# Will this change to a Trainium2 kernel pass its check?

The kernel runs 3 model parts in a row (unet, mamba780, pythia1b) on the 8 cores of one Trainium2 chip. It is written with Tile and Bass and kept as a source tree under src/, which a build step joins into one file. The check builds it, runs it in the instruction-level simulator with the race detector on, and compares the outputs with a reference. The source before the change passes.

## The change

~~~diff
--- a/src/mamba/ssd.py
+++ b/src/mamba/ssd.py
@@ -4,7 +4,7 @@
 from src.mamba import proj
 from src.mamba.config import ORDER
 LANE = {2: 3, 0: 4, 1: 2}
-INSIDE, BEFORE, DECAY, TURNED = (0, 5, 0), (3, None, 3), (None, (1, 2), (1, 2)), (4, 4, 7)
+INSIDE, BEFORE, DECAY, TURNED = (0, 5, 0), (3, None, 2), (None, (1, 2), (1, 2)), (4, 4, 7)
 def wide(col):
     return col.unsqueeze(2).to_broadcast([128, 6, 64])
 def heads(ap):
@@ -29,6 +29,17 @@
     g.tensor_tensor(heads(m["vdt"][:, b]), heads(m["vT"][:, b]), wide(m["dt"][:, b]), ALU.mult).then_inc(s.pool)
     proj.skip(kit, b, slice(0, 384), 0, 6)
     return n._replace(pool=n.pool + 2)
+def decays(kit, n, i):
+    s, b = kit.s, ORDER[i]
+    kit.nc.tensor.wait_ge(s.act, n.act)
+    kit.nc.tensor.wait_ge(s.dve, n.dve)
+    proj.decays(kit, DECAY[i], b)
+    kit.nc.scalar.wait_ge(s.dve, n.dve)
+    proj.fades(kit, n, b, (1, 2), DECAY[i])
+    return n._replace(pe=n.pe + 2, act=n.act + 6)
+def links(kit, n, i, act):
+    proj.links(kit, ORDER[i], i % 2, act - 6)
+    return n._replace(dve=n.dve + 6)
 def quadratic(kit, n, i, values_at, links_at):
     nc, m, s = kit.nc, kit.m, kit.s
     pe, b = nc.tensor, ORDER[i]
@@ -42,11 +53,12 @@
     mm.then_inc(s.pe)
     if b:
         pe.matmul(kit.ps[BEFORE[i]][:, 0:384], m["uS"][:, 4, 128 * b : 128 * b + 128], m["H"][:, b - 1], start=True, stop=True).then_inc(s.pe)
-def gated(kit, n, i, groups):
+    return n._replace(pe=n.pe + (2 if b else 1))
+def gated(kit, n, i, group):
     v, m, s = kit.nc.vector, kit.m, kit.s
     b = ORDER[i]
     inside = kit.ps[INSIDE[i]][:, 0:384]
-    v.wait_ge(s.pe, groups[-1])
+    v.wait_ge(s.pe, group)
     if b:
         v.tensor_tensor(heads(m["t1"]), heads(kit.ps[BEFORE[i]][:, 0:384]), wide(m["elr"][:, b]), ALU.mult).then_inc(s.dve)
         v.wait_ge(s.dve, n.dve + 1)
@@ -56,24 +68,13 @@
     else:
         v.tensor_tensor(m["yb"], inside, m["sz"][:, b], ALU.mult).then_inc(s.dve)
     return n._replace(dve=n.dve + (3 if b else 1))
-def chunk(kit, n, i, values_at):
+def turned(kit, n, i, gated_at):
     nc, m, s = kit.nc, kit.m, kit.s
     pe, v, g, b = nc.tensor, nc.vector, nc.gpsimd, ORDER[i]
-    if i:
-        pe.wait_ge(s.act, n.act)
-        pe.wait_ge(s.dve, n.dve)
-        proj.decays(kit, DECAY[i], b)
-        kit.nc.scalar.wait_ge(s.dve, n.dve)
-        proj.fades(kit, n, b, (1, 2), DECAY[i])
-        proj.links(kit, b, i % 2, n.act)
-        n = n._replace(pe=n.pe + 2, act=n.act + 6, dve=n.dve + 6)
-    quadratic(kit, n, i, values_at, n.dve)
-    groups = [n.pe + 1, n.pe + 2] if b else [n.pe + 1]
-    n = gated(kit, n, i, groups)._replace(pe=groups[-1])
     ys = m["ys"][:, i]
-    nc.scalar.wait_ge(s.dve, n.dve)
+    nc.scalar.wait_ge(s.dve, gated_at)
     nc.scalar.activation(m["t1"], m["yb"], ACT.Square, accum_out=ys[:, 384:386].bitcast(F32)).then_inc(s.act)
-    pe.wait_ge(s.dve, n.dve)
+    pe.wait_ge(s.dve, gated_at)
     ps = kit.psb(TURNED[i])
     for k in range(3):
         mm = pe.transpose(ps[:, 128 * k : 128 * k + 128], m["yb"][:, k::3], m["identb"])
@@ -87,4 +88,11 @@
     g.wait_ge(s.dve, n.dve + 3)
     exchange.send(kit, LANE[b], m[f"Y{b}"].bitcast(F32), ys[:, 0:386].bitcast(F32))
     return n._replace(pe=n.pe + 1, act=n.act + 1, dve=n.dve + 3, sent=n.sent + 16)
+def chunk(kit, n, i, values_at):
+    if i:
+        n = decays(kit, n, i)
+        n = links(kit, n, i, n.act)
+    n = quadratic(kit, n, i, values_at, n.dve)
+    n = gated(kit, n, i, n.pe)
+    return turned(kit, n, i, n.dve)
 
--- a/src/pythia/attn.py
+++ b/src/pythia/attn.py
@@ -58,10 +58,10 @@
         mm = pe.matmul(kit.ps[6][0:32, 256:257], m["prod"][:, e], m["onesf"][:, 0:1], start=e == 0, stop=e == 1)
     mm.then_inc(s.pe)
     return n._replace(pe=n.pe + 1)
-def turn(kit, n):
+def turn(kit, n, scored):
     nc, m, s = kit.nc, kit.m, kit.s
     v = nc.vector
-    v.wait_ge(s.pe, n.pe)
+    v.wait_ge(s.pe, scored)
     v.tensor_copy(m["s32"][:, FIRST:], kit.ps[5][:, FIRST:32]).then_inc(s.dve)
     nc.tensor.wait_ge(s.dve, n.dve + 1)
     nc.tensor.transpose(kit.ps[6][0:32, 0:128], m["s32"], m["identf"]).then_inc(s.pe)
@@ -72,7 +72,7 @@
 def softmax(kit, n):
     nc, m, s = kit.nc, kit.m, kit.s
     v, sx, p = nc.vector, m["sx"], m["pr"][:, 0:129]
-    v.wait_ge(s.dve, n.dve)
+    v.wait_ge(s.dve, n.dve - 1)
     v.tensor_reduce(sx[:, 0:1], m["sall"][:, 0:129], AX.X, ALU.max, negate=True).then_inc(s.dve)
     v.wait_ge(s.dve, n.dve + 1)
     v.tensor_scalar_mul(sx[:, 1:2], sx[:, 0:1], 0.0625).then_inc(s.dve)
--- a/src/pythia/block.py
+++ b/src/pythia/block.py
@@ -1,17 +1,26 @@
 from src.mamba import out, ssd
 from src.pythia import attn, ffn, final, norm
 def project(kit, n):
-    ready = n.dve + 24
-    n = norm.run(kit, n)
+    ready, decayed = n.dve + 24, []
+    def decays(kit, n):
+        decayed.append(ssd.decays(kit, n, 2))
+        return decayed[0]
+    n = norm.run(kit, n, decays)
+    n = ssd.links(kit, n, 2, decayed[0].act)
     n = attn.project(kit, n, ready)
     return ffn.up(kit, n, ready + 16), n
 def attend(kit, n, qkv, values):
     up = n
+    n = ssd.quadratic(kit, n, 2, values, qkv.dve)
+    inside = n.pe
     n = attn.combine(kit, n, qkv.act, qkv.dve)
     combined = n.dve
-    n = ssd.chunk(kit, n, 2, values)
+    n = ssd.gated(kit, n, 2, inside)
+    gated = n.dve
     n = attn.scores(kit, n, combined)
-    n = attn.turn(kit, n)
+    scored = n.pe
+    n = ssd.turned(kit, n, 2, gated)
+    n = attn.turn(kit, n, scored)
     n = ffn.hidden(kit, n, up.act, up.dve)
     hid = n.act - 1
     n = attn.softmax(kit, n)
@@ -19,8 +28,8 @@
     ffn.down(kit, hid)
     n = attn.weighted(kit, n)
     n = attn.values(kit, n, n.dve)
-    mixed = n.dve
+    n = ffn.attended(kit, n, n.dve)
+    n = final.send(kit, n)
     n = out.run(kit, n, 1, 0)
-    n = ffn.attended(kit, n, mixed)
-    return final.run(kit, n)
+    return final.finish(kit, n)
 
--- a/src/pythia/final.py
+++ b/src/pythia/final.py
@@ -1,12 +1,15 @@
 from src.common import exchange
 from src.common.kit import ALU
 from src.pythia.config import FIRST
-def run(kit, n):
-    nc, m, s = kit.nc, kit.m, kit.s
-    v, pe, g = nc.vector, nc.tensor, nc.gpsimd
+def send(kit, n):
+    g, m, s = kit.nc.gpsimd, kit.m, kit.s
     g.wait_ge(s.credit[0], 48)
     g.wait_ge(s.dve, n.dve)
     exchange.send(kit, 0, m["GP"], m["part"].rearrange("p c t -> p (c t)"))
+    return n._replace(sent=n.sent + 16)
+def finish(kit, n):
+    nc, m, s = kit.nc, kit.m, kit.s
+    v, pe = nc.vector, nc.tensor
     ps = kit.ps[5][:, 0:384].rearrange("p (c t) -> p c t", c=16)
     for lo, hi in ((0, 12), (12, 16)):
         pe.matmul(ps[:, lo:hi], m["identb"], m["xs"][:, lo % 12 : lo % 12 + hi - lo, FIRST:], start=lo == 0, stop=False)
@@ -25,5 +28,5 @@
     v.tensor_copy(m["orow"][:, 0:1024], kit.psb(6)[0:24]).then_inc(s.dve)
     nc.scalar.wait_ge(s.pe, n.pe + 3)
     nc.scalar.copy(m["orow"][:, 1024:2048], kit.psb(0)[0:24]).then_inc(s.act)
-    return n._replace(pe=n.pe + 3, act=n.act + 1, dve=n.dve + 2, sent=n.sent + 16)
+    return n._replace(pe=n.pe + 3, act=n.act + 1, dve=n.dve + 2)
 
--- a/src/pythia/norm.py
+++ b/src/pythia/norm.py
@@ -1,4 +1,5 @@
 from src.common import params
+from src.common import pe as pe_warm
 from src.common.kit import ALU
 from src.pythia.config import BA, BD, BM, BO, EPS, GA, GM
 from src.pythia.weights import PARAM_LOADS
@@ -14,7 +15,7 @@
     nc.vector.wait_ge(s.dve, n.dve + 1)
     nc.vector.tensor_tensor(m["bsum"], m["pp"][:, BO : BO + 16], m["pp"][:, BD : BD + 16], ALU.add).then_inc(s.dve)
     return n._replace(pe=n.pe + 1, dve=n.dve + 2)
-def run(kit, n):
+def run(kit, n, between):
     nc, m, s = kit.nc, kit.m, kit.s
     v, pe = nc.vector, nc.tensor
     x, st = m["Z2"].rearrange("p r c -> p (r c)")[R], m["lst"][R]
@@ -28,6 +29,7 @@
     mm.then_inc(s.pe)
     nc.scalar.wait_ge(s.pe, n.pe + 1)
     nc.scalar.copy(m["xs"], raw.rearrange("p (t k) -> p t k", k=32)).then_inc(s.act)
+    then = between(kit, n._replace(pe=n.pe + 1, act=n.act + 1))
     for i in range(3):
         v.bn_stats(st[:, 6 * i : 6 * i + 6], x[:, 512 * i : 512 * i + 512]).then_inc(s.dve)
     v.wait_ge(s.dve, n.dve + 1)
@@ -45,10 +47,11 @@
             pe.wait_ge(s.pool, n.pool + 1)
         else:
             pe.wait_ge(s.dve, n.dve + 5)
+        pe_warm.warm(kit, 5, 6)
         mm = pe.matmul(rows[:, i], st[:, col : col + 1].to_broadcast([32, 128]), m["identf"][R, R], start=True, stop=True)
     mm.then_inc(s.pe)
     v.wait_ge(s.act, n.act + 1)
-    v.wait_ge(s.pe, n.pe + 2)
+    v.wait_ge(s.pe, then.pe + 1)
     v.tensor_tensor(m["xh"], m["xs"], rows[:, 0:1].to_broadcast([128, 12, 32]), ALU.subtract).then_inc(s.dve)
     v.wait_ge(s.dve, n.dve + 7)
     v.tensor_tensor(m["xh"], m["xh"], rows[:, 1:2].to_broadcast([128, 12, 32]), ALU.mult).then_inc(s.dve)
@@ -57,5 +60,6 @@
         for t in range(16):
             g, b = (m["pp"][:, i + t : i + t + 1] for i in (gain, shift))
             v.tensor_scalar(m[name][:, t], m["xh"][:, t % 12], g, b, ALU.mult, ALU.add).then_inc(s.dve)
-    return n._replace(pe=n.pe + 2, act=n.act + 1, dve=n.dve + 40, pool=n.pool + 1)
+    pe_warm.warm(kit, 5, 8)
+    return then._replace(pe=then.pe + 1, dve=n.dve + 40, pool=n.pool + 1)
 
--- a/src/unet/weights.py
+++ b/src/unet/weights.py
@@ -1,16 +1,20 @@
 from concourse import bass
 from src.common import stream
 from src.unet.config import C1, C2, HEAD_PARAMS, PARAMS, ROWS, WK, WQ, WV, X
+def row(kit, name):
+    vec = kit.ins["unet_" + name]
+    return vec if len(vec.shape) == 2 else vec.unsqueeze(0)
 def begin(kit):
-    nc, m, ins, q = kit.nc, kit.m, kit.ins, kit.nc.scalar
-    stream.issue(kit, X, [(m["xo"], ins["unet_x"].rearrange("(b p) c -> p b c", p=128))])
-    row = lambda name: ins["unet_" + name] if len(ins["unet_" + name].shape) == 2 else ins["unet_" + name].unsqueeze(0)
+    m = kit.m
+    stream.issue(kit, X, [(m["xo"], kit.ins["unet_x"].rearrange("(b p) c -> p b c", p=128))])
     for i, name in enumerate(PARAMS):
-        q.dma_start(out=m["urow"][i : i + 1], in_=row(name)).then_inc(kit.s.par[0], 16)
+        kit.nc.scalar.dma_start(out=m["urow"][i : i + 1], in_=row(kit, name)).then_inc(kit.s.par[0], 16)
+def biases(kit):
+    q, m = kit.nc.sync, kit.m
     for name, dst, i in ROWS:
-        q.dma_start(out=m[dst][i : i + 1], in_=row(name)).then_inc(kit.s.par[1], 16)
+        q.dma_start(out=m[dst][i : i + 1], in_=row(kit, name)).then_inc(kit.s.par[1], 16)
     for i, name in enumerate(HEAD_PARAMS):
-        vec = ins["unet_" + name].rearrange("(t k) -> t k", k=128)
+        vec = kit.ins["unet_" + name].rearrange("(t k) -> t k", k=128)
         q.dma_start(out=m["hrow"][10 * i : 10 * i + 10], in_=vec).then_inc(kit.s.par[1], 16)
 def conv(kit, name, at):
     dst, loads = kit.m[name], []
@@ -22,6 +26,7 @@
 def convs(kit):
     begin(kit)
     conv(kit, "c1", C1)
+    biases(kit)
     for lane in range(3):
         stream.hold(kit, kit.s.recv[lane], 32)
     conv(kit, "c2", C2)
~~~

## Review

The diff splits ssd.chunk into parts, moves BEFORE[2] from PSUM bank 3 to bank 2, and weakens the softmax wait in src/pythia/attn.py to n.dve - 1. The attn.py hunks are the natural start: which tiles, banks and semaphore counts do combine, scores, turn and softmax use, and which writes stand behind the weakened wait?

~~~text
$ cat -n src/pythia/attn.py | sed -n '1,80p'
1	from src.common.kit import ACT, ALU, AX
2	from src.pythia.config import FIRST, QKV, V
3	from src.pythia.weights import PARAM_LOADS
4	def project(kit, n, ready):
5	    nc, m, s = kit.nc, kit.m, kit.s
6	    v, pe = nc.vector, nc.tensor
7	    halves = ((kit.ps[5], 0, 512), (kit.ps[6][:, 0:256], 512, 768))
8	    for load in range(QKV, QKV + 3):
9	        pe.wait_ge(s.ring[load % 8], 16 * (load // 8 + 1))
10	    pe.wait_ge(s.par[4], 16 * PARAM_LOADS)
11	    for t in range(16):
12	        pe.wait_ge(s.dve, ready - 15 + t)
13	        g = slice(32 * (t % 4), 32 * (t % 4) + 32)
14	        for ps, a, b in halves:
15	            pe.matmul(ps[g], m["hA"][:, t], m["pqkv"][:, t, a:b], start=t < 4, stop=t >= 12 and t % 4 != 0)
16	    for ps, a, b in halves:
17	        mm = pe.matmul(ps[0:32], m["ones"][0:1, 0:32], m["brow"][:, a:b], start=False, stop=True)
18	    mm.then_inc(s.pe)
19	    qk = kit.ps[5].rearrange("p (i e) -> p i e", i=2)
20	    lo, hi = qk[:, :, 0:32], qk[:, :, 32:64]
21	    cos, sin = (m["cs"][:, i : i + 1].to_broadcast([128, 2, 32]) for i in range(2))
22	    v.wait_ge(s.pe, n.pe + 1)
23	    for i, (a, b) in enumerate(((lo, cos), (hi, sin), (hi, cos), (lo, sin))):
24	        v.tensor_tensor(m["rt"][:, i], a, b, ALU.mult).then_inc(s.dve)
25	    v.tensor_copy(m["qkvp"][:, 0:2, 64:256], qk[:, :, 64:256]).then_inc(s.dve)
26	    v.wait_ge(s.dve, n.dve + 4)
27	    v.tensor_tensor(m["qkvp"][:, 0:2, 0:32], m["rt"][:, 0], m["rt"][:, 1], ALU.subtract).then_inc(s.dve)
28	    v.tensor_tensor(m["qkvp"][:, 0:2, 32:64], m["rt"][:, 2], m["rt"][:, 3], ALU.add).then_inc(s.dve)
29	    nc.scalar.wait_ge(s.pe, n.pe + 1)
30	    nc.scalar.copy(m["qkvp"][:, 2], kit.ps[6][:, 0:256]).then_inc(s.act)
31	    return n._replace(pe=n.pe + 1, act=n.act + 1, dve=n.dve + 7)
32	def combine(kit, n, act, dve):
33	    nc, m, s = kit.nc, kit.m, kit.s
34	    v = nc.vector
35	    flat, ps = m["qkvp"].rearrange("p k e -> p (k e)"), kit.ps[4][:, 0:192]
36	    nc.tensor.wait_ge(s.act, act)
37	    nc.tensor.wait_ge(s.dve, dve)
38	    for i in range(6):
39	        mm = nc.tensor.matmul(ps[:, 32 * i : 32 * i + 32], flat[:, 128 * i : 128 * i + 128], m["sel4b"], start=True, stop=True)
40	    mm.then_inc(s.pe)
41	    v.wait_ge(s.pe, n.pe + 1)
42	    v.tensor_copy(m["qT"], ps[:, 0:64].rearrange("p (e t) -> p e t", e=2)).then_inc(s.dve)
43	    v.tensor_copy(m["qkvT"].rearrange("p k t -> p (k t)"), ps).then_inc(s.dve)
44	    v.memset(m["s32"], 0.0).then_inc(s.dve)
45	    v.wait_ge(s.dve, n.dve + 2)
46	    v.tensor_tensor(m["prod"], m["qkvT"][:, 0:2], m["qkvT"][:, 2:4], ALU.mult).then_inc(s.dve)
47	    return n._replace(pe=n.pe + 1, dve=n.dve + 4)
48	def scores(kit, n, dve):
49	    nc, m, s = kit.nc, kit.m, kit.s
50	    pe, out = nc.tensor, kit.ps[5][:, 0:32]
51	    pe.wait_ge(s.dve, dve - 3)
52	    for b in range(24):
53	        t = FIRST + b
54	        for e in range(2):
55	            pe.matmul(out[:, t : t + 1], m["KT"][:, b, e], m["qT"][:, e, t : t + 1], start=e == 0, stop=e == 1)
56	    pe.wait_ge(s.dve, dve)
57	    for e in range(2):
58	        mm = pe.matmul(kit.ps[6][0:32, 256:257], m["prod"][:, e], m["onesf"][:, 0:1], start=e == 0, stop=e == 1)
59	    mm.then_inc(s.pe)
60	    return n._replace(pe=n.pe + 1)
61	def turn(kit, n):
62	    nc, m, s = kit.nc, kit.m, kit.s
63	    v = nc.vector
64	    v.wait_ge(s.pe, n.pe)
65	    v.tensor_copy(m["s32"][:, FIRST:], kit.ps[5][:, FIRST:32]).then_inc(s.dve)
66	    nc.tensor.wait_ge(s.dve, n.dve + 1)
67	    nc.tensor.transpose(kit.ps[6][0:32, 0:128], m["s32"], m["identf"]).then_inc(s.pe)
68	    v.wait_ge(s.pe, n.pe + 1)
69	    v.tensor_copy(m["sall"][:, 0:128], kit.ps[6][0:32, 0:128]).then_inc(s.dve)
70	    v.tensor_copy(m["sall"][:, 128:129], kit.ps[6][0:32, 256:257]).then_inc(s.dve)
71	    return n._replace(pe=n.pe + 1, dve=n.dve + 3)
72	def softmax(kit, n):
73	    nc, m, s = kit.nc, kit.m, kit.s
74	    v, sx, p = nc.vector, m["sx"], m["pr"][:, 0:129]
75	    v.wait_ge(s.dve, n.dve)
76	    v.tensor_reduce(sx[:, 0:1], m["sall"][:, 0:129], AX.X, ALU.max, negate=True).then_inc(s.dve)
77	    v.wait_ge(s.dve, n.dve + 1)
78	    v.tensor_scalar_mul(sx[:, 1:2], sx[:, 0:1], 0.0625).then_inc(s.dve)
79	    nc.scalar.wait_ge(s.dve, n.dve + 2)
80	    nc.scalar.activation(p, m["sall"][:, 0:129], ACT.Exp, bias=sx[:, 1:2], scale=0.0625, accum_out=sx[:, 2:3]).then_inc(s.act)
~~~

Lines 69-70 write sall as the last two DVE steps of turn; block.py places ffn.hidden between turn and softmax, so n.dve - 1 covers sall only if hidden adds a DVE step. How many steps does hidden in src/pythia/ffn.py add, and which banks does up hold?

~~~text
$ cat -n src/pythia/ffn.py | sed -n '1,60p'
1	from src.common.kit import ACT, ALU
2	from src.pythia.config import BU, DOWN, FIRST, OUT, UP
3	BANKS = (1, 2, 3, 7)
4	def up(kit, n, ready):
5	    nc, m, s = kit.nc, kit.m, kit.s
6	    pe = nc.tensor
7	    for load in range(UP, UP + 4):
8	        pe.wait_ge(s.ring[load % 8], 16 * (load // 8 + 1))
9	    for t in range(16):
10	        pe.wait_ge(s.dve, ready - 15 + t)
11	        g = slice(32 * (t % 4), 32 * (t % 4) + 32)
12	        for i in range(2):
13	            mm = pe.matmul(kit.ps[(3, 7)[i]][g], m["hM"][:, t], m["pup"][:, t, 512 * i : 512 * i + 512], start=t < 4, stop=t >= 12)
14	    mm.then_inc(s.pe)
15	    nc.vector.wait_ge(s.pe, n.pe + 1)
16	    nc.vector.tensor_copy(m["upS"][:, 0:512], kit.ps[3]).then_inc(s.dve)
17	    nc.scalar.wait_ge(s.pe, n.pe + 1)
18	    nc.scalar.copy(m["upS"][:, 512:1024], kit.ps[7]).then_inc(s.act)
19	    return n._replace(pe=n.pe + 1, act=n.act + 1, dve=n.dve + 1)
20	def hidden(kit, n, act, dve):
21	    nc, m, s = kit.nc, kit.m, kit.s
22	    ps = kit.ps[1][:, 0:256]
23	    nc.tensor.wait_ge(s.act, act)
24	    nc.tensor.wait_ge(s.dve, dve)
25	    for k in range(8):
26	        mm = nc.tensor.matmul(ps[:, 32 * k : 32 * k + 32], m["upS"][:, 128 * k : 128 * k + 128], m["sel4b"], start=True, stop=True)
27	    mm.then_inc(s.pe)
28	    bias = m["pp"][:, BU : BU + 8].unsqueeze(2).to_broadcast([128, 8, 32])
29	    nc.vector.wait_ge(s.pe, n.pe + 1)
30	    nc.vector.tensor_tensor(m["pre"], ps.rearrange("p (k t) -> p k t", k=8), bias, ALU.add).then_inc(s.dve)
31	    nc.scalar.wait_ge(s.dve, n.dve + 1)
32	    nc.scalar.activation(m["hid"], m["pre"], ACT.Gelu_apprx_tanh).then_inc(s.act)
33	    nc.scalar.activation(m["sx"][:, 4:5], m["mhalf"][0:32], ACT.Exp).then_inc(s.act)
34	    return n._replace(pe=n.pe + 1, act=n.act + 2, dve=n.dve + 1)
35	def product(kit, i, lhs, rhs, last):
36	    g = slice(32 * (i % 4), 32 * (i % 4) + 32)
37	    for k, bank in enumerate(BANKS):
38	        mm = kit.nc.tensor.matmul(kit.ps[bank][g], lhs, rhs[:, 512 * k : 512 * k + 512], start=i < 4, stop=last)
39	    return mm
40	def down(kit, act):
41	    pe, m, s = kit.nc.tensor, kit.m, kit.s
42	    for load in range(DOWN, DOWN + 4):
43	        pe.wait_ge(s.ring[load % 8], 16 * (load // 8 + 1))
44	    pe.wait_ge(s.act, act)
45	    rows = [m[name][:, k] for name, count in (("pdA", 2), ("pdB", 1), ("pdC", 2), ("pdD", 3)) for k in range(count)]
46	    for k in range(8):
47	        product(kit, k, m["hid"][:, k], rows[k], k in (6, 7))
48	def attended(kit, n, dve):
49	    nc, m, s = kit.nc, kit.m, kit.s
50	    pe = nc.tensor
51	    pe.wait_ge(s.ring[OUT % 8], 16 * (OUT // 8 + 1))
52	    pe.wait_ge(s.dve, dve)
53	    for e in range(2):
54	        mm = product(kit, 8 + e, m["mixT"][:, e], m["pwo"][:, e], True)
55	    mm.then_inc(s.pe)
56	    for k, bank in enumerate(BANKS):
57	        out = m["dsb"][:, 512 * k : 512 * k + 512]
58	        engine = (nc.vector, nc.scalar)[k % 2]
59	        engine.wait_ge(s.pe, n.pe + 1)
60	        (nc.scalar.copy(out, kit.ps[bank]).then_inc(s.act) if k % 2 else nc.vector.tensor_copy(out, kit.ps[bank]).then_inc(s.dve))
~~~

Line 30 is the DVE step of hidden and line 34 counts it, so n.dve - 1 reaches the sall copies of turn. Line 18 lets ScalarE read bank 7 into upS, and TURNED[2] in the diff is 7: a further hazard is a transpose into bank 7 before that read. Which waits stand before the quadratic matmuls and the transposes in src/mamba/ssd.py?

~~~text
$ cat -n src/mamba/ssd.py | sed -n '1,80p'
1	from src.common import exchange
2	from src.common.arena import F32
3	from src.common.kit import ACT, ALU
4	from src.mamba import proj
5	from src.mamba.config import ORDER
6	LANE = {2: 3, 0: 4, 1: 2}
7	INSIDE, BEFORE, DECAY, TURNED = (0, 5, 0), (3, None, 3), (None, (1, 2), (1, 2)), (4, 4, 7)
8	def wide(col):
9	    return col.unsqueeze(2).to_broadcast([128, 6, 64])
10	def heads(ap):
11	    return ap.rearrange("p (h e) -> p h e", h=6)
12	def states(kit, n):
13	    nc, m, s = kit.nc, kit.m, kit.s
14	    v = nc.vector
15	    nc.tensor.wait_ge(s.act, n.act)
16	    nc.tensor.wait_ge(s.dve, n.dve)
17	    for b in range(2):
18	        mm = nc.tensor.matmul(kit.ps[6 + b][:, 0:384], m["pn"][:, b], m["vde"][:, b], start=True, stop=True)
19	    mm.then_inc(s.pe)
20	    v.wait_ge(s.pe, n.pe + 1)
21	    v.tensor_tensor(heads(m["t1"]), heads(kit.ps[6][:, 0:384]), wide(m["ec"][:, 1]), ALU.mult).then_inc(s.dve)
22	    v.wait_ge(s.dve, n.dve + 1)
23	    v.tensor_tensor(m["H"][:, 1], m["t1"], kit.ps[7][:, 0:384], ALU.add).then_inc(s.dve)
24	    nc.scalar.wait_ge(s.dve, n.dve + 1)
25	    nc.scalar.copy(m["H"][:, 0], kit.ps[6][:, 0:384]).then_inc(s.act)
26	    return n._replace(pe=n.pe + 1, act=n.act + 1, dve=n.dve + 2)
27	def values(kit, n, b):
28	    g, m, s = kit.nc.gpsimd, kit.m, kit.s
29	    g.tensor_tensor(heads(m["vdt"][:, b]), heads(m["vT"][:, b]), wide(m["dt"][:, b]), ALU.mult).then_inc(s.pool)
30	    proj.skip(kit, b, slice(0, 384), 0, 6)
31	    return n._replace(pool=n.pool + 2)
32	def quadratic(kit, n, i, values_at, links_at):
33	    nc, m, s = kit.nc, kit.m, kit.s
34	    pe, b = nc.tensor, ORDER[i]
35	    inside = kit.ps[INSIDE[i]][:, 0:384]
36	    pe.wait_ge(s.pool, values_at)
37	    pe.wait_ge(s.dve, links_at)
38	    pe.matmul(inside, m["identb"], m["vs"][:, b], start=True, stop=False)
39	    for h in range(6):
40	        part = slice(64 * h, 64 * h + 64)
41	        mm = pe.matmul(inside[:, part], m["lk"][:, i % 2, h], m["vdt"][:, b, part], start=False, stop=h == 5)
42	    mm.then_inc(s.pe)
43	    if b:
44	        pe.matmul(kit.ps[BEFORE[i]][:, 0:384], m["uS"][:, 4, 128 * b : 128 * b + 128], m["H"][:, b - 1], start=True, stop=True).then_inc(s.pe)
45	def gated(kit, n, i, groups):
46	    v, m, s = kit.nc.vector, kit.m, kit.s
47	    b = ORDER[i]
48	    inside = kit.ps[INSIDE[i]][:, 0:384]
49	    v.wait_ge(s.pe, groups[-1])
50	    if b:
51	        v.tensor_tensor(heads(m["t1"]), heads(kit.ps[BEFORE[i]][:, 0:384]), wide(m["elr"][:, b]), ALU.mult).then_inc(s.dve)
52	        v.wait_ge(s.dve, n.dve + 1)
53	        v.tensor_tensor(m["t1"], m["t1"], inside, ALU.add).then_inc(s.dve)
54	        v.wait_ge(s.dve, n.dve + 2)
55	        v.tensor_tensor(m["yb"], m["t1"], m["sz"][:, b], ALU.mult).then_inc(s.dve)
56	    else:
57	        v.tensor_tensor(m["yb"], inside, m["sz"][:, b], ALU.mult).then_inc(s.dve)
58	    return n._replace(dve=n.dve + (3 if b else 1))
59	def chunk(kit, n, i, values_at):
60	    nc, m, s = kit.nc, kit.m, kit.s
61	    pe, v, g, b = nc.tensor, nc.vector, nc.gpsimd, ORDER[i]
62	    if i:
63	        pe.wait_ge(s.act, n.act)
64	        pe.wait_ge(s.dve, n.dve)
65	        proj.decays(kit, DECAY[i], b)
66	        kit.nc.scalar.wait_ge(s.dve, n.dve)
67	        proj.fades(kit, n, b, (1, 2), DECAY[i])
68	        proj.links(kit, b, i % 2, n.act)
69	        n = n._replace(pe=n.pe + 2, act=n.act + 6, dve=n.dve + 6)
70	    quadratic(kit, n, i, values_at, n.dve)
71	    groups = [n.pe + 1, n.pe + 2] if b else [n.pe + 1]
72	    n = gated(kit, n, i, groups)._replace(pe=groups[-1])
73	    ys = m["ys"][:, i]
74	    nc.scalar.wait_ge(s.dve, n.dve)
75	    nc.scalar.activation(m["t1"], m["yb"], ACT.Square, accum_out=ys[:, 384:386].bitcast(F32)).then_inc(s.act)
76	    pe.wait_ge(s.dve, n.dve)
77	    ps = kit.psb(TURNED[i])
78	    for k in range(3):
79	        mm = pe.transpose(ps[:, 128 * k : 128 * k + 128], m["yb"][:, k::3], m["identb"])
80	    mm.then_inc(s.pe)
~~~

Lines 36-37 let the quadratic matmuls wait for s.pool and s.dve, and line 76 lets the transposes wait for s.dve alone; lines 63-64, which held PE at the then n.act, move into norm.run in the diff. Where does the caller place project and attend, how is ORDER set, and how does psb map to a bank?

~~~text
$ grep -rnE 'block\.(attend|project)|attn\.(values|weighted)\(|ssd\.(chunk|values|states|links)\(|norm\.run|final\.run|ORDER =|def psb|def ps\b|ps = |psb = |self\.ps|FIRST =|PSUM|unet\.weights|weights\.(begin|convs)|HEAD_PARAMS|par\[1\]|def (decays|fades|links|warm)' src
src/mamba/proj.py:33:def decays(kit, banks, b):
src/mamba/proj.py:37:            ps = kit.ps[bank][:, 128 * h : 128 * h + 128]
src/mamba/proj.py:133:def fades(kit, n, b, groups, banks):
src/mamba/proj.py:140:def links(kit, b, slot, act):
src/mamba/config.py:13:ORDER = (2, 0, 1)
src/mamba/block.py:5:    n = prenorm.run(kit, n)
src/mamba/block.py:9:    n = ssd.states(kit, n)
src/mamba/block.py:10:    n = ssd.chunk(kit, n, 0, n.pool)
src/mamba/block.py:11:    n = ssd.values(kit, n, 0)
src/mamba/block.py:14:    n = ssd.chunk(kit, n, 1, first)
src/mamba/block.py:16:    n = ssd.values(kit, n, 1)
src/mamba/weights.py:28:    g, taps = ins["mamba780_g_a"], ins["mamba780_taps"]
src/mamba/ssd.py:71:    groups = [n.pe + 1, n.pe + 2] if b else [n.pe + 1]
src/mamba/ssd.py:77:    ps = kit.psb(TURNED[i])
src/mamba/out.py:11:    Y, r, ps = m[f"Y{b}"], m["mrs"][:, b], kit.ps[bank][:, 0:COLS]
src/pythia/final.py:10:    ps = kit.ps[5][:, 0:384].rearrange("p (c t) -> p c t", c=16)
src/pythia/attn.py:35:    flat, ps = m["qkvp"].rearrange("p k e -> p (k e)"), kit.ps[4][:, 0:192]
src/pythia/block.py:5:    n = norm.run(kit, n)
src/pythia/block.py:12:    n = ssd.chunk(kit, n, 2, values)
src/pythia/block.py:20:    n = attn.weighted(kit, n)
src/pythia/block.py:21:    n = attn.values(kit, n, n.dve)
src/pythia/block.py:25:    return final.run(kit, n)
src/pythia/ffn.py:22:    ps = kit.ps[1][:, 0:256]
src/pythia/cache.py:9:        ps = kit.psb(banks[i % 2])
src/schedule.py:17:    weights.convs(kit)
src/schedule.py:54:        n = block.project(kit, n)
src/schedule.py:64:        n, qkv = pythia_block.project(kit, n)
src/schedule.py:67:        n = pythia_block.attend(kit, n, qkv, values)
src/common/kit.py:31:        self.ps = arena.banks(tc.nc)
src/common/kit.py:34:    def psb(self, bank):
src/common/kit.py:35:        return self.ps[bank].bitcast(arena.BF16)
src/common/pe.py:1:def warm(kit, bank, count):
src/unet/intake.py:5:from src.unet.config import B1, EPS, G1, HEAD_PARAMS, PARAMS, X
src/unet/intake.py:46:    g, core, k = nc.gpsimd, kit.core["gpsimd"], 10 * len(HEAD_PARAMS)
src/unet/intake.py:47:    nc.tensor.wait_ge(s.par[1], 112)
src/unet/config.py:14:HEAD_PARAMS = ("b_q", "b_k", "b_v")
src/unet/attn.py:33:            ps = kit.ps[6 + b // 2][:, 256 * (b % 2) : 256 * (b % 2) + 256]
src/unet/conv.py:52:    pe.wait_ge(s.par[1], 112)
src/unet/weights.py:3:from src.unet.config import C1, C2, HEAD_PARAMS, PARAMS, ROWS, WK, WQ, WV, X
src/unet/weights.py:11:        q.dma_start(out=m[dst][i : i + 1], in_=row(name)).then_inc(kit.s.par[1], 16)
(42 lines in all)
~~~

src/mamba/config.py line 13 makes ORDER[2] equal 1, so the BEFORE matmul into bank 2 runs; src/common/kit.py line 35 makes psb(7) the same bytes as bank 7. src/schedule.py lines 64-67 hold project and attend. What stands between them there, in particular waits of PE that could follow the ScalarE copy of bank 7, and where does values come from?

~~~text
$ cat -n src/schedule.py | sed -n '1,78p'
1	from src.common import consts, exchange, pe, stream
2	from src.common.kit import N
3	from src.mamba import block, handover, out, prenorm, proj
4	from src.mamba import plan as mamba_plan
5	from src.mamba import weights as mamba_weights
6	from src.pythia import block as pythia_block
7	from src.pythia import cache, norm
8	from src.pythia import plan as pythia_plan
9	from src.pythia import weights as pythia_weights
10	from src.pythia.config import END, OUT, V
11	from src.unet import attn, conv, intake, output, weights
12	from src.unet import plan as unet_plan
13	GRANTS = 8
14	ROWS = [*consts.ROWS, *unet_plan.ROWS, *mamba_plan.ROWS, *pythia_plan.ROWS]
15	def early_loads(kit):
16	    recv = kit.s.recv
17	    weights.convs(kit)
18	    stream.hold(kit, recv[2], 64)
19	    weights.projections(kit, "kq")
20	    stream.hold(kit, recv[2], 112)
21	    weights.projections(kit, "v")
22	    at = mamba_weights.run(kit)
23	    pythia_weights.cache(kit, "pK", at)
24	    stream.hold(kit, recv[5], 48)
25	    pythia_weights.cache(kit, "pV", V)
26	    pythia_weights.first(kit)
27	def unet(kit, n):
28	    n = consts.build(kit, n)
29	    early_loads(kit)
30	    n = intake.run(kit, n)
31	    n = conv.first(kit, n, mamba_weights.params)
32	    n = conv.second(kit, n, pythia_weights.parameters)
33	    n = attn.run(kit, n)
34	    n = cache.turn(kit, n, range(3), (2, 6))
35	    n = output.run(kit, n)
36	    return cache.turn(kit, n, range(3, 6), (2, 6))
37	def settle(kit, n):
38	    g, s = kit.nc.gpsimd, kit.s
39	    for lane, count in ((6, 64), (5, 64), (7, 16), (0, 128)):
40	        g.wait_ge(s.recv[lane], count)
41	    g.wait_ge(s.sent, n.sent)
42	    g.wait_ge(s.gone, 16 * GRANTS)
43	    for i in range(8):
44	        g.wait_ge(s.ring[i], 16 * ((END - 1 - i) // 8 + 1))
45	    g.sem_inc(s.settled, 1)
46	def run(kit):
47	    s, m, done = kit.s, kit.m, {}
48	    with kit.tc.tile_critical(name="all", done=done):
49	        n = unet(kit, N())
50	        turned = n.pe
51	        n = norm.setup(kit, n, 4)
52	        n = prenorm.setup(kit, n)
53	        pe.warm(kit, 1, 20)
54	        n = block.project(kit, n)
55	        stream.hold(kit, s.pe, turned)
56	        at = pythia_weights.rest(kit, "pwo", OUT)
57	        at = pythia_weights.rest(kit, "pdB", at)
58	        for name, group in (("pdA", 8), ("pdC", 17)):
59	            stream.hold(kit, s.pe, n.pe - proj.PE_END + group)
60	            at = pythia_weights.rest(kit, name, at)
61	        n = block.scan(kit, n)
62	        values = n.pool - 4
63	        rows = n
64	        n, qkv = pythia_block.project(kit, n)
65	        stream.hold(kit, s.pe, qkv.pe)
66	        pythia_weights.rest(kit, "pdD", at)
67	        n = pythia_block.attend(kit, n, qkv, values)
68	        settle(kit, n)
69	        done[s.act, rows.act] = [m["y0n"]]
70	        done[s.pool, rows.pool] = [m["y0n"]]
71	        done[s.act, n.act] = done[s.dve, n.dve] = [m["orow"]]
72	        done[s.pool, n.pool] = []
73	        done[s.settled, 1] = [ap for name, ap in m.items() if name not in ("y0n", "orow")] + kit.ps
74	    handover.store(kit)
75	    for b in range(3):
76	        out.store(kit, b)
77	    kit.nc.sync.dma_start(out=kit.outs[2], in_=m["orow"])
~~~

src/schedule.py lines 64-67 put only a stream.hold and pythia_weights.rest between project and attend, lines that show no PE wait; values is n.pool - 4 after block.scan. Bank 2 is now written by quadratic after fades may read it, since DECAY[2] is (1, 2) in the diff. Which act count do fades and links of src/mamba/proj.py give and wait for, and could links cover ScalarE's later bank 7 read?

~~~text
$ cat -n src/mamba/proj.py | sed -n '125,165p'
125	    a.activation(flat("dte"), flat("dte"), ACT.Exp).then_inc(s.act)
126	    fades(kit, n, 2, (15, 16), (3, 4))
127	    silu_conv(14, 2, 0)
128	    silu_conv(18, 1, 1)
129	    by_position(19, 2, 0)
130	    silu_conv(20, 5, 2)
131	    by_position(21, 1, 1)
132	    by_position(22, 5, 2)
133	def fades(kit, n, b, groups, banks):
134	    a, m, s = kit.nc.scalar, kit.m, kit.s
135	    for i in range(2):
136	        a.wait_ge(s.pe, n.pe + groups[i])
137	        for h in range(3):
138	            bias = m["nlr"][:, b, 3 * i + h : 3 * i + h + 1]
139	            a.activation(m["fd"][:, 3 * i + h], kit.ps[banks[i]][:, 128 * h : 128 * h + 128], ACT.Exp, bias=bias).then_inc(s.act)
140	def links(kit, b, slot, act):
141	    v, m, s = kit.nc.vector, kit.m, kit.s
142	    for h in range(6):
143	        v.wait_ge(s.act, act + 1 + h)
144	        v.tensor_tensor(m["lk"][:, slot, h], m["fd"][:, h], m["gT"][:, b], ALU.mult).then_inc(s.dve)
145	def run_dve(kit, n):
146	    nc, m, s = kit.nc, kit.m, kit.s
147	    v = nc.vector
148	    pe, act = (lambda k: v.wait_ge(s.pe, n.pe + k)), (lambda k: v.wait_ge(s.act, n.act + k))
149	    def scaled(group, bank, k):
150	        pe(group)
151	        v.tensor_tensor(m["up"][:, k, 3:387], kit.ps[bank][:, 0:384], m["rbc"], ALU.mult).then_inc(s.dve)
152	    def step(b):
153	        pe(Z_PE[b])
154	        v.scalar_tensor_tensor(m["dx"][:, b], kit.ps[Z_BANK[b]][:, 384:390], m["rst"][:, b : b + 1], m["dtb"], ALU.mult, ALU.add).then_inc(s.dve)
155	    def factors(k, bank, group):
156	        pe(group)
157	        for b, dst, f in ((0, m["vde"][:, 0], "dte"), (1, m["vde"][:, 1], "dte"), (2, m["vdt"][:, 2], "dt")):
158	            out = dst[:, 128 * k : 128 * k + 128].rearrange("p (h e) -> p h e", h=2)
159	            val = kit.psb(bank)[:, 128 * b : 128 * b + 128].rearrange("p (h e) -> p h e", h=2)
160	            v.tensor_tensor(out, val, m[f][:, b, 2 * k : 2 * k + 2].unsqueeze(2).to_broadcast([128, 2, 64]), ALU.mult).then_inc(s.dve)
161	    act(1)
162	    scaled(1, 0, 3)
163	    step(2)
164	    scaled(3, 1, 4)
165	    step(0)
~~~

Lines 143-144 make each link wait for its own fade, up to decayed[0].act, so the qkv.dve wait of quadratic orders bank 2 after fades; links come before up and cannot cover the later bank 7 read. The diff also puts decays and pe_warm.warm(kit, 5, ...) inside norm.run. Which banks hold raw and rows in src/pythia/norm.py, and which counts do its waits use?

~~~text
$ cat -n src/pythia/norm.py | sed -n '1,62p'
1	from src.common import params
2	from src.common.kit import ALU
3	from src.pythia.config import BA, BD, BM, BO, EPS, GA, GM
4	from src.pythia.weights import PARAM_LOADS
5	R = slice(96, 128)
6	def setup(kit, n, bank):
7	    nc, m, s = kit.nc, kit.m, kit.s
8	    nc.tensor.wait_ge(s.par[4], 16 * PARAM_LOADS)
9	    nc.tensor.wait_ge(s.dve, n.dve)
10	    nc.tensor.wait_ge(s.act, n.act)
11	    params.turn(kit, m["prows"][0:104], kit.psb(bank)[:, 0:104]).then_inc(s.pe)
12	    nc.vector.wait_ge(s.pe, n.pe + 1)
13	    nc.vector.tensor_copy(m["pp"][:, 0:104], kit.psb(bank)[:, 0:104]).then_inc(s.dve)
14	    nc.vector.wait_ge(s.dve, n.dve + 1)
15	    nc.vector.tensor_tensor(m["bsum"], m["pp"][:, BO : BO + 16], m["pp"][:, BD : BD + 16], ALU.add).then_inc(s.dve)
16	    return n._replace(pe=n.pe + 1, dve=n.dve + 2)
17	def run(kit, n):
18	    nc, m, s = kit.nc, kit.m, kit.s
19	    v, pe = nc.vector, nc.tensor
20	    x, st = m["Z2"].rearrange("p r c -> p (r c)")[R], m["lst"][R]
21	    for engine in (v, pe):
22	        engine.wait_ge(s.recv[5], 64)
23	    raw = kit.psb(3)[:, 0:384]
24	    pe.wait_ge(s.dve, n.dve)
25	    pe.wait_ge(s.act, n.act)
26	    for t in range(12):
27	        mm = pe.transpose(raw[:, 32 * t : 32 * t + 32], x[:, 128 * t : 128 * t + 128], m["identb"][R, R])
28	    mm.then_inc(s.pe)
29	    nc.scalar.wait_ge(s.pe, n.pe + 1)
30	    nc.scalar.copy(m["xs"], raw.rearrange("p (t k) -> p t k", k=32)).then_inc(s.act)
31	    for i in range(3):
32	        v.bn_stats(st[:, 6 * i : 6 * i + 6], x[:, 512 * i : 512 * i + 512]).then_inc(s.dve)
33	    v.wait_ge(s.dve, n.dve + 1)
34	    v.tensor_copy(st[:, 18:24], st[:, 0:6]).then_inc(s.dve)
35	    v.wait_ge(s.dve, n.dve + 4)
36	    v.bn_aggr(st[:, 24:26], st[:, 0:24]).then_inc(s.dve)
37	    v.wait_ge(s.dve, n.dve + 5)
38	    v.tensor_scalar_add(st[:, 26:27], st[:, 25:26], EPS).then_inc(s.dve)
39	    nc.gpsimd.wait_ge(s.pool, n.pool)
40	    nc.gpsimd.wait_ge(s.dve, n.dve + 6)
41	    nc.gpsimd.tensor_tensor(st[:, 27:28], st[:, 26:27], m["mhalf"][R], ALU.pow).then_inc(s.pool)
42	    rows = kit.ps[4][:, 0:64].rearrange("p (i k) -> p i k", i=2)
43	    for i, col in enumerate((24, 27)):
44	        if i:
45	            pe.wait_ge(s.pool, n.pool + 1)
46	        else:
47	            pe.wait_ge(s.dve, n.dve + 5)
48	        mm = pe.matmul(rows[:, i], st[:, col : col + 1].to_broadcast([32, 128]), m["identf"][R, R], start=True, stop=True)
49	    mm.then_inc(s.pe)
50	    v.wait_ge(s.act, n.act + 1)
51	    v.wait_ge(s.pe, n.pe + 2)
52	    v.tensor_tensor(m["xh"], m["xs"], rows[:, 0:1].to_broadcast([128, 12, 32]), ALU.subtract).then_inc(s.dve)
53	    v.wait_ge(s.dve, n.dve + 7)
54	    v.tensor_tensor(m["xh"], m["xh"], rows[:, 1:2].to_broadcast([128, 12, 32]), ALU.mult).then_inc(s.dve)
55	    v.wait_ge(s.dve, n.dve + 8)
56	    for name, gain, shift in (("hA", GA, BA), ("hM", GM, BM)):
57	        for t in range(16):
58	            g, b = (m["pp"][:, i + t : i + t + 1] for i in (gain, shift))
59	            v.tensor_scalar(m[name][:, t], m["xh"][:, t % 12], g, b, ALU.mult, ALU.add).then_inc(s.dve)
60	    return n._replace(pe=n.pe + 2, act=n.act + 1, dve=n.dve + 40, pool=n.pool + 1)
~~~

norm.run keeps raw in bank 3 and rows in bank 4, so neither decays (banks 1 and 2) nor warm (bank 5) writes them; line 50 leads up's bank 3 write behind the xs copy. Fades and links are now issued ahead of attn.project and ffn.up: where do the plans place lk, fd, t1, yb, upS, hA, hM?

~~~text
$ grep -rnE '^ROWS|"(lk|fd|gT|nlr|t1|yb|ys|upS|hA|hM|xh|xs|rt|qkvp|sall|sx|dsb|part|hrow|urow|pup|pqkv|elr|vs|vdt|sz|uS|H|Y1|GP)", ?[\[(0-9]' src
src/mamba/plan.py:6:ROWS = [
src/mamba/plan.py:48:    ("lk", 47136, (128, 2, 6, 128), BF16, M_PROJ, P_AT),
src/pythia/plan.py:4:ROWS = [
src/pythia/plan.py:7:    ("pqkv", 110720, (128, 16, 768), BF16, U_IN, P_QKV),
src/pythia/plan.py:8:    ("pup", 135296, (128, 16, 1024), BF16, U_IN, P_FF),
src/pythia/plan.py:19:    ("xh", 3072, (128, 12, 32), F32, P_LN, P_LN),
src/pythia/plan.py:20:    ("xs", 192704, (128, 12, 32), BF16, P_LN, P_END),
src/pythia/plan.py:21:    ("hA", 68800, (128, 16, 32), BF16, P_LN, P_QKV),
src/pythia/plan.py:22:    ("hM", 69824, (128, 16, 32), BF16, P_LN, P_FF),
src/pythia/plan.py:24:    ("qkvp", 199616, (128, 3, 256), BF16, P_QKV, P_QKV),
src/pythia/plan.py:25:    ("rt", 59392, (128, 4, 2, 32), F32, P_QKV, P_QKV),
src/pythia/plan.py:32:    ("sx", 40896, (32, 8), F32, P_AT, P_AT),
src/pythia/plan.py:33:    ("sall", 70848, (32, 132), F32, P_AT, P_AT),
src/pythia/plan.py:39:    ("part", 59392, (128, 16, 24), BF16, P_END, P_END),
src/pythia/plan.py:43:    ("GP", 33792, (128, 8, 384), BF16, P_LN, P_END),
src/schedule.py:14:ROWS = [*consts.ROWS, *unet_plan.ROWS, *mamba_plan.ROWS, *pythia_plan.ROWS]
src/common/consts.py:4:ROWS = [
src/unet/config.py:5:ROWS = (("b_c1c", "crow1", 0), ("time", "crow1", 1), ("b_c2c", "crow2", 0), ("b_o", "urow_o", 0))
src/unet/plan.py:4:ROWS = [
~~~

The grep gave lk at 47136 for phases M_PROJ to P_AT, xh at 3072, hA at 68800, hM at 69824, rt at 59392 and part at 59392, but no row for fd, t1, yb, upS or the other Mamba tiles in the pattern's form. At which bytes and phases does src/mamba/plan.py hold fd, gT, nlr, t1 and the Y tiles that moved decays and out.run use?

~~~text
$ cat -n src/mamba/plan.py | sed -n '1,70p'
1	from src.common.arena import BF16, F32, M_OUT, M_PRE, M_PROJ, M_SSD, P_AT, P_END, U_IN, U_O
2	D = 168064
3	S = 5120
4	V = 69824
5	C = 209312
6	ROWS = [
7	    ("mz", 51200, (128, 12, 392), BF16, U_IN, M_PROJ),
8	    ("mu", 60608, (128, 12, 384), BF16, U_IN, M_PROJ),
9	    ("mpg", V, (128, 12, 256), BF16, U_IN, M_PROJ),
10	    ("mwo", 76928, (128, 24, 192), BF16, U_IN, M_OUT),
11	    ("G0", 30720, (128, 10, 512), BF16, U_O, M_SSD),
12	    ("y0n", D, (128, 4, 1536), BF16, M_SSD, P_END),
13	    ("xg", D + 12288, (128, 12, 384), BF16, M_PRE, M_PROJ),
14	    ("up", D + 21504, (128, 5, 388), BF16, M_PROJ, M_PROJ),
15	    ("uS", D + 25408, (128, 5, 384), BF16, M_PROJ, P_AT),
16	    ("sz", D + 29248, (128, 3, 384), BF16, M_PROJ, P_AT),
17	    ("rbc", D + 31552, (128, 384), F32, M_PRE, M_PROJ),
18	    ("t1", D + 33088, (128, 384), F32, M_SSD, P_AT),
19	    ("yb", D + 34624, (128, 384), BF16, M_SSD, P_AT),
20	    ("sqb", 40960, (128, 10, 384), BF16, M_PRE, M_PRE),
21	    ("dup", D, (128, 384), BF16, M_PRE, M_PRE),
22	    ("dg", 0, (128, 20, 128), BF16, M_PRE, M_PROJ),
23	    ("gob", 50912, (128, 3), BF16, U_IN, P_AT),
24	    ("mrows", 50560, (128, 128), BF16, U_IN, M_PRE),
25	    ("pm", S, (128, 36), F32, M_PRE, P_AT),
26	    ("rst", S + 160, (128, 3), F32, M_PRE, M_PROJ),
27	    ("mrs", S + 192, (128, 3, 2), F32, M_OUT, P_AT),
28	    ("dtb", 50816, (128, 6), BF16, U_IN, M_PROJ),
29	    ("alog", 50848, (128, 6), BF16, U_IN, M_PROJ),
30	    ("skp", 50880, (128, 6), BF16, U_IN, P_AT),
31	    ("aneg", S + 320, (128, 6), F32, M_PRE, M_PROJ),
32	    ("wts", S + 352, (128, 10), BF16, M_PRE, M_PRE),
33	    ("dx", S + 384, (128, 3, 6), F32, M_PROJ, M_PROJ),
34	    ("dl", S + 480, (128, 3, 6), F32, M_PROJ, M_PROJ),
35	    ("dt", S + 576, (128, 3, 6), F32, M_PROJ, P_AT),
36	    ("dA", S + 672, (128, 3, 6), F32, M_PROJ, M_SSD),
37	    ("lr", S + 768, (128, 3, 6), F32, M_PROJ, M_SSD),
38	    ("nlr", S + 864, (128, 3, 6), F32, M_PROJ, P_AT),
39	    ("elr", S + 960, (128, 3, 6), F32, M_PROJ, P_AT),
40	    ("dte", S + 1056, (128, 3, 6), F32, M_PROJ, M_SSD),
41	    ("ec", S + 1152, (128, 3, 6), F32, M_PROJ, P_AT),
42	    ("dAb", C, (128, 2, 18), BF16, M_PROJ, P_AT),
43	    ("trib", C + 96, (128, 128), BF16, U_IN, P_AT),
44	    ("vT", S + 1312, (128, 3, 384), BF16, M_PROJ, P_AT),
45	    ("vdt", S + 3616, (128, 3, 384), BF16, M_PROJ, P_AT),
46	    ("vs", S + 5920, (128, 3, 384), BF16, M_PROJ, P_AT),
47	    ("fd", S + 8224, (128, 6, 128), BF16, M_PROJ, P_AT),
48	    ("lk", 47136, (128, 2, 6, 128), BF16, M_PROJ, P_AT),
49	    ("vde", V, (128, 2, 384), BF16, M_SSD, M_SSD),
50	    ("pn", V + 1536, (128, 2, 128), BF16, M_SSD, M_SSD),
51	    ("gT", V + 2048, (128, 3, 128), BF16, M_SSD, P_AT),
52	    ("H", V + 2816, (128, 2, 384), BF16, M_SSD, P_AT),
53	    ("ys", V + 4352, (128, 3, 400), BF16, M_SSD, P_AT),
54	    ("Y2", 40960, (128, 8, 386), BF16, M_PROJ, M_OUT),
55	    ("Y0", D + 12288, (128, 8, 386), BF16, M_SSD, P_AT),
56	    ("Y1", D + 18464, (128, 8, 386), BF16, M_SSD, P_AT),
57	    ("xres", C + 352, (128, 3, 192), BF16, M_SSD, P_AT),
58	    ("yo", C + 1504, (128, 3, 192), BF16, M_SSD, P_AT),
59	    ("Z2", 27648, (128, 8, 192), BF16, M_OUT, P_END),
60	    ("Z0", 30720, (128, 8, 192), BF16, M_OUT, P_END),
61	    ("Z1", 0, (128, 8, 192), BF16, M_OUT, P_END),
62	]
~~~

src/mamba/plan.py holds lk, fd, gT, nlr, t1, yb and Y1 through P_AT, so decays inside norm.run and links right after it meet none of these tiles expired. The diff also puts out.run after ffn.attended and final.send; mrs, xres, yo and Y1 end at P_AT. At which bytes and phases does src/pythia/plan.py hold dsb, part, GP and the other late tiles?

~~~text
$ cat -n src/pythia/plan.py | sed -n '1,50p'
1	from src.common.arena import BF16, F32, M_SSD, P_AT, P_END, P_FF, P_LN, P_QKV, U_IN, U_O
2	C = 206848
3	T = 40960
4	ROWS = [
5	    ("pK", 86144, (128, 24, 256), BF16, U_IN, U_O),
6	    ("pV", 98432, (128, 24, 256), BF16, U_IN, P_AT),
7	    ("pqkv", 110720, (128, 16, 768), BF16, U_IN, P_QKV),
8	    ("pup", 135296, (128, 16, 1024), BF16, U_IN, P_FF),
9	    ("KT", 15360, (128, 24, 2, 128), BF16, U_O, P_AT),
10	    ("pwo", 86144, (128, 2, 2048), BF16, M_SSD, P_FF),
11	    ("pdB", 94336, (128, 1, 2048), BF16, M_SSD, P_FF),
12	    ("pdA", 51200, (128, 2, 2048), BF16, M_SSD, P_FF),
13	    ("pdC", 60608, (128, 2, 2048), BF16, M_SSD, P_FF),
14	    ("pdD", 110720, (128, 3, 2048), BF16, P_AT, P_FF),
15	    ("prows", C, (128, 128), BF16, U_IN, P_LN),
16	    ("brow", C + 256, (1, 768), BF16, U_IN, P_QKV),
17	    ("cs", C + 1792, (128, 2, 32), BF16, U_IN, P_QKV),
18	    ("pp", C + 1920, (128, 112), F32, U_O, P_END),
19	    ("xh", 3072, (128, 12, 32), F32, P_LN, P_LN),
20	    ("xs", 192704, (128, 12, 32), BF16, P_LN, P_END),
21	    ("hA", 68800, (128, 16, 32), BF16, P_LN, P_QKV),
22	    ("hM", 69824, (128, 16, 32), BF16, P_LN, P_FF),
23	    ("lst", 211968, (128, 32), F32, P_LN, P_LN),
24	    ("qkvp", 199616, (128, 3, 256), BF16, P_QKV, P_QKV),
25	    ("rt", 59392, (128, 4, 2, 32), F32, P_QKV, P_QKV),
26	    ("qT", 4608, (128, 2, 32), BF16, P_QKV, P_AT),
27	    ("s32", 4736, (128, 32), F32, P_QKV, P_AT),
28	    ("prod", 4864, (128, 2, 32), F32, P_QKV, P_AT),
29	    ("qkvT", 39936, (128, 6, 32), F32, P_QKV, P_AT),
30	    ("pTb", 40704, (128, 32), BF16, P_AT, P_AT),
31	    ("mixT", 40768, (128, 2, 32), BF16, P_AT, P_FF),
32	    ("sx", 40896, (32, 8), F32, P_AT, P_AT),
33	    ("sall", 70848, (32, 132), F32, P_AT, P_AT),
34	    ("pr", 68800, (32, 132), F32, P_AT, P_AT),
35	    ("upS", T, (128, 1024), BF16, P_QKV, P_FF),
36	    ("dsb", T + 2048, (128, 2048), BF16, P_FF, P_FF),
37	    ("pre", 3072, (128, 8, 32), F32, P_AT, P_FF),
38	    ("hid", 4096, (128, 8, 32), BF16, P_AT, P_FF),
39	    ("part", 59392, (128, 16, 24), BF16, P_END, P_END),
40	    ("fin", 3072, (128, 16, 24), BF16, P_END, P_END),
41	    ("orow", T, (24, 2048), BF16, P_END, P_END),
42	    ("bsum", C + 2368, (128, 16), F32, U_O, P_END),
43	    ("GP", 33792, (128, 8, 384), BF16, P_LN, P_END),
44	]
~~~

src/pythia/plan.py ends upS at 43008, dsb at 47104, and lk starts at 47136, while part (59392 to 60160) lies between pdA and pdC, so attended's tiles miss lk and Y1. final.send now holds GpSimd for credit[0] at 48 ahead of out.run. Who grants credit[0], where, and which lines raise par[1]?

~~~text
$ grep -rnE 'credit|GRANTS|grant\(|par\[1\]|def (hold|issue|send)|gone|recv\[0\]|y = nc.sync|q = .*(sync|gpsimd)|def run\(kit, n, b|vec\.unsqueeze' src
src/mamba/proj.py:195:    exchange.grant(kit, 1, [kit.m["Y2"], kit.m["Y0"], kit.m["Y1"]])
src/mamba/proj.py:196:    exchange.grant(kit, 2, [kit.m["Z2"]])
src/mamba/block.py:20:    exchange.grant(kit, 3, [m["Z0"], m["Z1"]])
src/mamba/block.py:21:    exchange.grant(kit, 0, [m["GP"]])
src/mamba/ssd.py:85:    g.wait_ge(s.credit[1], 32)
src/mamba/out.py:8:def run(kit, n, b, bank):
src/mamba/out.py:30:    g.wait_ge(*((s.credit[2], 32) if b == 2 else (s.credit[3], 16)))
src/pythia/final.py:7:    g.wait_ge(s.credit[0], 48)
src/pythia/final.py:13:    pe.wait_ge(s.recv[0], 128)
src/schedule.py:13:GRANTS = 8
src/schedule.py:42:    g.wait_ge(s.gone, 16 * GRANTS)
src/common/kit.py:20:        self.sent, self.gone, self.settled = (tc.alloc_semaphore(n) for n in ("sent", "gone", "settled"))
src/common/kit.py:22:        self.credit = [tc.alloc_semaphore(f"credit{i}", fresh=True) for i in range(4)]
src/common/stream.py:2:def hold(kit, sem, value):
src/common/stream.py:4:def issue(kit, first, loads, engine=None):
src/common/exchange.py:1:def grant(kit, which, bufs):
src/common/exchange.py:2:    kit.nc.gpsimd.remote_sem_update_broadcast(kit.s.credit[which], kit.s.gone, release=bufs)
src/common/exchange.py:5:def send(kit, lane, dst, src):
src/common/exchange.py:7:def send_rem(kit, lane, dst, src):
src/common/exchange.py:10:def send_woven(kit, lane, dst, src):
src/unet/intake.py:47:    nc.tensor.wait_ge(s.par[1], 112)
src/unet/intake.py:74:    exchange.grant(kit, 0, [m["G"]])
src/unet/output.py:41:    g.wait_ge(s.credit[2], 16)
src/unet/attn.py:155:    exchange.grant(kit, 1, [m["Gm"]])
src/unet/attn.py:159:    exchange.grant(kit, 2, [m["G0"]])
src/unet/attn.py:160:    g.wait_ge(s.credit[1], 16)
src/unet/conv.py:52:    pe.wait_ge(s.par[1], 112)
src/unet/conv.py:72:    g.wait_ge(s.credit[0], 16 * rnd)
src/unet/conv.py:98:    exchange.grant(kit, 0, [kit.m["G"]])
src/unet/weights.py:11:        q.dma_start(out=m[dst][i : i + 1], in_=row(name)).then_inc(kit.s.par[1], 16)
src/unet/weights.py:14:        q.dma_start(out=m["hrow"][10 * i : 10 * i + 10], in_=vec).then_inc(kit.s.par[1], 16)
src/unet/share.py:10:def send_main(kit, rnd, lane, dst, src):
src/unet/share.py:12:def send_rem(kit, rnd, lane, dst, src):
~~~

src/mamba/block.py line 21 grants GP's credit[0] within scan, before attend, and src/unet/intake.py line 74 and conv.py line 98 grant G, so the send hold likely ends. par[1] gains its counts from lines 11 and 14 alone. The diff's other move remains: which waits and banks does src/mamba/out.py use now that run(kit, n, 1, 0) follows ffn.attended?

~~~text
$ cat -n src/mamba/out.py | sed -n '1,50p'
1	from src.common import exchange
2	from src.common.kit import ALU, AX
3	from src.common.arena import F32
4	from src.mamba.config import COLS, EPS, WO
5	from src.mamba.ssd import LANE
6	GATHERED = {2: 32, 0: 32, 1: 144}
7	ZLANE = {2: 5, 0: 6, 1: 7}
8	def run(kit, n, b, bank):
9	    nc, m, s = kit.nc, kit.m, kit.s
10	    v, pe, g = nc.vector, nc.tensor, nc.gpsimd
11	    Y, r, ps = m[f"Y{b}"], m["mrs"][:, b], kit.ps[bank][:, 0:COLS]
12	    v.wait_ge(s.recv[LANE[b]], GATHERED[b])
13	    sums = Y[:, :, 384:386].bitcast(F32).rearrange("p r one -> p (r one)")
14	    v.tensor_reduce(r[:, 0:1], sums, AX.X, ALU.add).then_inc(s.dve)
15	    v.wait_ge(s.dve, n.dve + 1)
16	    v.tensor_scalar(r[:, 0:1], r[:, 0:1], 1.0 / 3072.0, EPS, ALU.mult, ALU.add).then_inc(s.dve)
17	    g.wait_ge(s.dve, n.dve + 2)
18	    g.tensor_tensor(r[:, 1:2], r[:, 0:1], m["mhalf"], ALU.pow).then_inc(s.pool)
19	    pe.wait_ge(s.recv[LANE[b]], GATHERED[b])
20	    pe.wait_ge(s.ring[WO % 8], 16 * (WO // 8 + 1))
21	    pe.wait_ge(s.dve, n.dve)
22	    pe.wait_ge(s.act, n.act)
23	    for k in range(24):
24	        lhs = Y[:, k // 3, 128 * (k % 3) : 128 * (k % 3) + 128]
25	        mm = pe.matmul(ps, lhs, m["mwo"][:, k], start=k == 0, stop=k == 23)
26	    mm.then_inc(s.pe)
27	    v.wait_ge(s.pool, n.pool + 1)
28	    v.wait_ge(s.pe, n.pe + 1)
29	    v.scalar_tensor_tensor(m["yo"][:, b], ps, r[:, 1:2], m["xres"][:, b], ALU.mult, ALU.add).then_inc(s.dve)
30	    g.wait_ge(*((s.credit[2], 32) if b == 2 else (s.credit[3], 16)))
31	    g.wait_ge(s.dve, n.dve + 3)
32	    exchange.send(kit, ZLANE[b], m[f"Z{b}"], m["yo"][:, b])
33	    return n._replace(pe=n.pe + 1, dve=n.dve + 3, pool=n.pool + 1, sent=n.sent + 16)
34	def store(kit, b):
35	    kit.nc.sync.dma_start(out=kit.outs[1][128 * b : 128 * b + 128], in_=kit.m[f"Z{b}"].rearrange("p r c -> p (r c)"))
~~~

src/mamba/out.py lines 19-25 keep their own recv, ring, DVE and ScalarE waits before bank 0, so the move after attended leaves those matmuls guarded. Bank 7 stays unguarded between ScalarE's upS copy and the early transposes. The bank 0 handover from out.run to final.finish is still open, since its lines were not all read. Does the check report the bank 7 conflict?

## Verdict

1. The change moves decays and fades of ssd.chunk into norm.run and links right after it, puts quadratic ahead of combine, and puts turned behind scores, still ahead of ffn.hidden.
2. Closed: softmax's n.dve - 1 covers sall, because hidden adds one DVE step (ffn.py 30, 34). Bank 2: links wait for each fade (proj.py 143-144), and quadratic waits for qkv.dve. fd, lk and gT live through P_AT (mamba/plan.py 47-51). raw and rows use banks 3 and 4 (norm.py 23, 42). credit[0] for GP is granted in mamba/block.py 21.
3. Main risk, bank 7: ScalarE copies bank 7 into upS (ffn.py 17-18) after up. TURNED[2] is 7, and psb is a view of the same bank (kit.py 35). Formerly PE waited for n.act, which included that copy, in chunk (ssd.py 63) before the transposes.
4. Now PE passes waits for values_at, qkv.dve, qkv.act, the combine steps and gated_at. qkv.act precedes up's increment. The DVE steps behind gated_at from up's on, namely ffn.py 15-16, attn.py 41-46 and gated, wait for PE and DVE, not s.act. The wait for up.act stands in hidden (ffn.py 23), after the transposes.
5. So the transposes overwrite bank 7 bytes with nothing ordering them after ScalarE's read: a data race.
6. Open, weighed lower: the bank 0 handover from out.run to final.finish, and the stream order of biases.

Forecast: data race.

## The check

~~~text
tile_stack_unet_mamba780_pythia1b.py: 36 modules, 1851 lines
E   concourse.bass_interp.WorkerRaceCondition: Worker process crashed during simulation: 1 (exit code 1), 2 (exit code 1), 3 (exit code 1), 4 (exit code 1), 5 (exit code 1), 6 (exit code 1), 7 (exit code 1), 8 (exit code 1)
E   Worker 1 raised bass_rust.PsumBankConflict: PSUM bank conflict (core 0): PE WRITE(bank7) and the earlier Activation READ(bank7) both use PSUM bank 7, partitions 0-31, and nothing orders them: the earlier instruction is Activation instruction #146 and engine PE is only synchronized with Activation instructions through #145. Two engines may not access one 2048-byte PSUM bank within the same 32-partition quadrant at the same time, reads included and whether or not their bytes overlap (here partitions 0-127 on Activation and 0-127 on PE): the bank is one single-ported RAM per partition and the hardware does not arbitrate. On trn2 the NEFF runs to completion and NRT reports TRAINIUM_NC_ERROR_TYPE_PSUM_COLLISION (NRT_EXEC_COMPLETED_WITH_ERR, code 1004), a colliding read can return corrupted data and a colliding Activation or DVE write is mostly dropped; measured for every pairing of a PE write, an Activation read or write and a DVE read or write in one block, clean across quadrants and across banks. Order the two with a semaphore wait, or put them on different banks. (neuron-cc's sched
E   Prior Instruction I-2487 : ACT TensorCopy wait:S[pe_at]>=106 out=[dt.bfloat16@timed_kernel/upS_227_set+512:[[1024, 128], [1, 512]]] in=[dt.float32@bank7_set:[[512, 128], [1, 512]]]  update:S[act_at]++1 layer=timed_kernel
E   Current Instruction I-2576 :  PE Matmult wait:S[dve_at]>=317 out=[dt.bfloat16@bank7_set:[[1024, 128], [1, 128]]] in=[dt.bfloat16@timed_kernel/identb_95_set:[[128, 128], [1, 128]], dt.bfloat16@timed_kernel/yb_154_set:[[384, 128], [3, 128]]] start_tensor_calc=True stop_tensor_calc=True is_transpose=True tile_size=(128, 128) tile_position=(0, 0)  layer=timed_kernel
E   Prior READ AP: PhysicalAccessPattern(ap=[[512, 128], [1, 512]], offset=0, dtype=dt.float32, dynamic_ap_info=None, memref='bank7', memsetref='bank7_set', shape_register=None, bass_ap=None)
E   Current WRITE AP: PhysicalAccessPattern(ap=[[1024, 128], [1, 128]], offset=0, dtype=dt.bfloat16, dynamic_ap_info=None, memref='bank7', memsetref='bank7_set', shape_register=None, bass_ap=None)
E   Prior Instruction Traceback:
E     File "test_sim_stack_unet_mamba780_pythia1b.py", line 1161, in test_tile_stack_unet_mamba780_pythia1b
E       _rtest()
E     File "test_sim_stack_unet_mamba780_pythia1b.py", line 867, in test_tile_stack_unet_mamba780_pythia1b
E       _ret = tile_stack_unet_mamba780_pythia1b_kernel(tc, ins, outs)
E     File "src/main.py:10, in tile_stack_unet_mamba780_pythia1b_kernel
E       schedule__run(kit)
E     File "src/schedule.py:64, in schedule__run
E       n, qkv = pythia_block__project(kit, n)
E     File "src/pythia/block.py:11, in pythia_block__project
E       return pythia_ffn__up(kit, n, ready + 16), n
E     File "src/pythia/ffn.py:18, in pythia_ffn__up
E       nc.scalar.copy(m["upS"][:, 512:1024], kit.ps[7]).then_inc(s.act)
E   Current Instruction Traceback:
E     File "test_sim_stack_unet_mamba780_pythia1b.py", line 1161, in test_tile_stack_unet_mamba780_pythia1b
E       _rtest()
E     File "test_sim_stack_unet_mamba780_pythia1b.py", line 867, in test_tile_stack_unet_mamba780_pythia1b
E       _ret = tile_stack_unet_mamba780_pythia1b_kernel(tc, ins, outs)
E     File "src/main.py:10, in tile_stack_unet_mamba780_pythia1b_kernel
E       schedule__run(kit)
E     File "src/schedule.py:67, in schedule__run
E       n = pythia_block__attend(kit, n, qkv, values)
E     File "src/pythia/block.py:22, in pythia_block__attend
E       n = mamba_ssd__turned(kit, n, 2, gated)
E     File "src/mamba/ssd.py:80, in mamba_ssd__turned
E       mm = pe.transpose(ps[:, 128 * k : 128 * k + 128], m["yb"][:, k::3], m["identb"])
E   (The other workers' errors are in this exception's `raised`, and on stderr.)
1 failed
~~~

## Finding the cause

The check stops at PE's write of bank 7 from src/mamba/ssd.py line 80 against ScalarE's read from src/pythia/ffn.py line 18: PE is synchronized with Activation through #145, and the read is #146. In the changed src/pythia/block.py, which counts are in reach just ahead of turned, so that PE can wait for that copy there?

~~~text
$ cat -n src/pythia/block.py | sed -n '1,36p'
1	from src.mamba import out, ssd
2	from src.pythia import attn, ffn, final, norm
3	def project(kit, n):
4	    ready, decayed = n.dve + 24, []
5	    def decays(kit, n):
6	        decayed.append(ssd.decays(kit, n, 2))
7	        return decayed[0]
8	    n = norm.run(kit, n, decays)
9	    n = ssd.links(kit, n, 2, decayed[0].act)
10	    n = attn.project(kit, n, ready)
11	    return ffn.up(kit, n, ready + 16), n
12	def attend(kit, n, qkv, values):
13	    up = n
14	    n = ssd.quadratic(kit, n, 2, values, qkv.dve)
15	    inside = n.pe
16	    n = attn.combine(kit, n, qkv.act, qkv.dve)
17	    combined = n.dve
18	    n = ssd.gated(kit, n, 2, inside)
19	    gated = n.dve
20	    n = attn.scores(kit, n, combined)
21	    scored = n.pe
22	    n = ssd.turned(kit, n, 2, gated)
23	    n = attn.turn(kit, n, scored)
24	    n = ffn.hidden(kit, n, up.act, up.dve)
25	    hid = n.act - 1
26	    n = attn.softmax(kit, n)
27	    n = out.run(kit, n, 0, 0)
28	    ffn.down(kit, hid)
29	    n = attn.weighted(kit, n)
30	    n = attn.values(kit, n, n.dve)
31	    n = ffn.attended(kit, n, n.dve)
32	    n = final.send(kit, n)
33	    n = out.run(kit, n, 1, 0)
34	    return final.finish(kit, n)
~~~

The message also says that, within the same 32-partition quadrant, accesses of two engines to one bank that nothing orders conflict even where their bytes do not overlap, and the bank 0 handover from out.run to final.finish was left open before. Which waits and banks does finish in the changed src/pythia/final.py use after out.run has read bank 0 on the vector engine?

~~~text
$ cat -n src/pythia/final.py | sed -n '1,34p'
1	from src.common import exchange
2	from src.common.kit import ALU
3	from src.pythia.config import FIRST
4	def send(kit, n):
5	    g, m, s = kit.nc.gpsimd, kit.m, kit.s
6	    g.wait_ge(s.credit[0], 48)
7	    g.wait_ge(s.dve, n.dve)
8	    exchange.send(kit, 0, m["GP"], m["part"].rearrange("p c t -> p (c t)"))
9	    return n._replace(sent=n.sent + 16)
10	def finish(kit, n):
11	    nc, m, s = kit.nc, kit.m, kit.s
12	    v, pe = nc.vector, nc.tensor
13	    ps = kit.ps[5][:, 0:384].rearrange("p (c t) -> p c t", c=16)
14	    for lo, hi in ((0, 12), (12, 16)):
15	        pe.matmul(ps[:, lo:hi], m["identb"], m["xs"][:, lo % 12 : lo % 12 + hi - lo, FIRST:], start=lo == 0, stop=False)
16	    pe.wait_ge(s.recv[0], 128)
17	    for r in range(8):
18	        mm = pe.matmul(kit.ps[5][:, 0:384], m["identb"], m["GP"][:, r], start=False, stop=r == 7)
19	    mm.then_inc(s.pe)
20	    v.wait_ge(s.pe, n.pe + 1)
21	    v.tensor_tensor(m["fin"], ps, m["bsum"].unsqueeze(2).to_broadcast([128, 16, 24]), ALU.add).then_inc(s.dve)
22	    pe.wait_ge(s.dve, n.dve + 1)
23	    for half in range(2):
24	        for k in range(8):
25	            mm = pe.transpose(kit.psb((6, 0)[half])[0:24, 128 * k : 128 * k + 128], m["fin"][:, 8 * half + k], m["identb"])
26	        mm.then_inc(s.pe)
27	    v.wait_ge(s.pe, n.pe + 2)
28	    v.tensor_copy(m["orow"][:, 0:1024], kit.psb(6)[0:24]).then_inc(s.dve)
29	    nc.scalar.wait_ge(s.pe, n.pe + 3)
30	    nc.scalar.copy(m["orow"][:, 1024:2048], kit.psb(0)[0:24]).then_inc(s.act)
31	    return n._replace(pe=n.pe + 3, act=n.act + 1, dve=n.dve + 2)
~~~

The changed src/pythia/block.py binds up at line 13 and still has up.act in reach at line 22, just ahead of turned; finish lines 20-22 wait for n.dve + 1 behind out.run, so bank 0 is ordered there. Does one PE wait for up.act before line 22 remove the bank 7 conflict and let the check end cleanly?

The message names a PE write of bank 7 (src/mamba/ssd.py line 80) and the earlier Activation read #146 (src/pythia/ffn.py line 18), with PE synchronized only through #145. Before the change, chunk let PE wait for n.act after up, and this count included that read. The change moved that wait with decays into norm.run, ahead of up. In attend, quadratic waits for qkv.dve, combine for qkv.act, and turned for gated, a DVE count. The qkv.act count is the one before up's increment, and the DVE steps from up's to those of gated do not wait for s.act. Line 24, hidden, waits for up.act too late. The decisive line of the change is block.py line 22, turned without a wait for up.act.

~~~diff
--- a/src/pythia/block.py
+++ b/src/pythia/block.py
@@ -19,6 +19,7 @@
     gated = n.dve
     n = attn.scores(kit, n, combined)
     scored = n.pe
+    kit.nc.tensor.wait_ge(kit.s.act, up.act)
     n = ssd.turned(kit, n, 2, gated)
     n = attn.turn(kit, n, scored)
     n = ffn.hidden(kit, n, up.act, up.dve)
~~~

The bank 7 conflict should disappear, because PE waits for the upS copy of ScalarE before the first transpose. The new wait likely adds no cycle, since that copy depends on up's own matmuls, which precede it on PE. The check likely passes, with outputs equal to the reference.

~~~text
tile_stack_unet_mamba780_pythia1b.py: 36 modules, 1852 lines
Relative error of output 0 in the simulator: 3.719e-03
Relative error of output 1 in the simulator: 5.310e-03
Relative error of output 2 in the simulator: 6.142e-03
1 passed
~~~

## Why

In src/pythia/ffn.py line 18 ScalarE copies bank 7 into upS and raises s.act; turned in src/mamba/ssd.py has PE transpose yb into bank 7 for i = 2. Before the change, chunk made PE wait for n.act, a count that included that copy. The change moved the wait with decays into norm.run, ahead of up, so PE's latest s.act wait before the transposes was combine's, for qkv.act, one count short. The check reported a PsumBankConflict: the read was Activation instruction #146, PE was synchronized only through #145. One added PE wait for up.act before turned, with nothing else altered, made the check pass.

In this kernel these bank 7 transposes held where PE had first waited for the s.act count that included the upS copy, and failed where its latest s.act wait stopped one count short.

Read before the verdict: src/pythia/attn.py:1-80, src/pythia/ffn.py:1-60, src/mamba/ssd.py:1-80, src/schedule.py:1-78, src/mamba/proj.py:125-165, src/pythia/norm.py:1-62, src/mamba/plan.py:1-70, src/pythia/plan.py:1-50, src/mamba/out.py:1-50.
